# Will this change to a Trainium2 kernel pass its check?

The kernel runs 3 model parts in a row (loftr, citri, dsdec) on the 8 cores of one Trainium2 chip. It is written with Tile and Bass and kept as a source tree under src/, which a build step joins into one file. The check builds it, runs it in the instruction-level simulator with the race detector on, and compares the outputs with a reference. The source before the change passes.

## The change

~~~diff
--- a/src/common/arena.py
+++ b/src/common/arena.py
@@ -14,7 +14,7 @@
     ("ident", [128, 128], BF), ("ones5", [128, 128], BF), ("ones10", [128, 128], BF), ("ones11", [128, 128], BF),
     ("e0", [128, 182], BF), ("edge", [128, 4], F32), ("eps", [128, 2], F32), ("brow", [128, 4, 512], BF),
     ("vr1", [8, 128], BF), ("vr1b", [20, 128], BF), ("vc1", [128, 28], F32), ("vr2", [88, 128], BF), ("vr2b", [57, 128], BF), ("vc2", [128, 145], F32),
-    ("vr3", [32, 128], BF), ("vc3", [128, 32], F32), ("turn", [64, 64], BF), ("gc", [6, 512], BF), ("cs", [64, 2], F32), ("csb", [64, 2], BF),
+    ("vr3", [32, 128], BF), ("vc3", [128, 32], F32), ("turn", [64, 64], BF), ("dbgt", [2, 72], BF), ("gc", [6, 512], BF), ("cs", [64, 2], F32), ("csb", [64, 2], BF),
 ]
 ACT1 = [
     ("x", [128, 2, 512], BF), ("xh", [128, 2, 512], BF), ("st1", [128, 2, 6], F32), ("mv1", [128, 2, 2], F32), ("rs1", [128, 2], F32),
--- a/src/common/exchange.py
+++ b/src/common/exchange.py
@@ -65,4 +65,18 @@
     order = mybir.DependencyInfo(mybir.DependencyClass.Sync, mybir.DependencyReason.DATA)
     k.tc.add_manual_dep(store.ins, send.ins.name, order, reason="behind the send")
     k.tc.no_sync_barrier()
+def debug(k, dbg, loc):
+    pool = k.nc.gpsimd
+    for arm in pool.switch_core_id(n=CHIP_ARMS):
+        rank = arm.logical % 8
+        if rank:
+            pool.remote_sem_update(remote_sem=dbg[rank], local_sem=loc, **target(arm, 0))
+            pool.wait_ge(loc, engines(arm))
+            for j in range(1, 8):
+                pool.nop().then_inc(dbg[j], engines(BY_CORE[j]))
+def debug_wait(k, dbg, engine, e):
+    for j in range(1, 8):
+        engine.wait_ge(dbg[j], engines(BY_CORE[j]))
+        c = 4 * j + 32 * e
+        engine.dma_start(out=k.a.dbgt[:, c:c + 4], in_=k.a.dbgt[:, 64:68]).then_inc(k.small[4], 16)
 
--- a/src/schedule.py
+++ b/src/schedule.py
@@ -15,7 +15,7 @@
     return k.tc.tile_critical(name=f"section{i}", done=done)
 def first(k):
     with section(k, 0, "01234567", "ident ones5 ones10 ones11 e0 eps edge x vr1 vr1b brow vc1 xh st1 mv1 rs1 hT neg ek kk vv qT sn sd wk wv wq wo "
-                 "vr2 vr2b vc2 gl vr3 gc csb", (0, 4, k.a.ssend[:])):
+                 "vr2 vr2b vc2 gl vr3 gc csb dbgt", (0, 4, k.a.ssend[:])):
         load.start(k)
         n = consts.fixed(k, START)
         k.nc.tensor.wait_ge(k.dve, 1)
@@ -35,13 +35,20 @@
         n = consts.means(k, n)
         n = state.blank(k, n)
         consts.warm(k, 3, 24)
+        k.nc.vector.memset(k.a.dbgt[:], 0.0).then_inc(k.dve, 1)
+        n = n._replace(dve=n.dve + 1)
+        k.dbg = [[k.tc.alloc_semaphore(f"dbg{e}_{j}", fresh=True) for j in range(8)] for e in range(2)]
+        k.loc = [k.tc.alloc_semaphore(f"dloc{e}") for e in range(2)]
+        k.nc.gpsimd.wait_ge(k.mark[0], 4)
+        exchange.debug(k, k.dbg[0], k.loc[0])
         close(k, n, k.fin[0])
     return n
 def second(k, n):
     a = k.a
     with section(k, 1, "01234567", "ident e0 ones5 ones10 eps edge sall sn sd qT neg mixT x brow wo x1b mu1 c1 c1q rs2 h2 gb1 vc1 vc2 diag wmup hid1 wmdown wup "
-                 "wdown wsq wex y0c y0o vr3 vc3 csb cs turn ub mu2 c2 c2q rs3 gb2 hid2 wq3 wkv wuk lat0 lat1 lat2 lat3 lat4 lat5 rot qs qpad latz PT",
+                 "wdown wsq wex y0c y0o vr3 vc3 csb cs turn ub mu2 c2 c2q rs3 gb2 hid2 wq3 wkv wuk lat0 lat1 lat2 lat3 lat4 lat5 rot qs qpad latz PT dbgt",
                  (11, 1, a.h3[:])):
+        exchange.debug_wait(k, k.dbg[0], k.nc.sync, 0)
         stream.behind(k, 1)
         n = load3.columns(k, n)
         n = mlp.bias(k, n)
@@ -79,9 +86,12 @@
         close(k, n, k.fin[7])
     k.tc.no_sync_barrier()
     ffn.parts(k, n)
-    with section(k, 8, "01234567", "ident ones5 y0o vc2 hid2 precv wdown yT ysum ysb wsq wuk wukT lat0 lat1 lat2 latT", (1, 3, a.e2s[:])):
+    with section(k, 8, "01234567", "ident ones5 y0o vc2 hid2 precv wdown yT ysum ysb wsq wuk wukT lat0 lat1 lat2 latT dbgt", (1, 3, a.e2s[:])):
         n = ffn.down(k, n)
         n = gate.squeeze(k, n, k.mark[1])
+        k.nc.gpsimd.wait_ge(k.mark[1], 3)
+        exchange.debug(k, k.dbg[1], k.loc[1])
+        exchange.debug_wait(k, k.dbg[1], k.nc.sync, 1)
         n = cache.keys(k, n)
         n = cache.latents(k, n, 0, ((3, 5, 7), (4, 6, 1)), ((k.act, n.act), (k.dve, n.dve)))
         consts.warm(k, 0, 20)
~~~

## Review

The diff adds debug and debug_wait, a dbgt tile, new semaphores and waits on k.mark inside first and in section 8. Starting from the hunks in src/schedule.py: what does first set up, and which increments, engines and counts stand ahead of the added lines?

~~~text
$ cat -n src/schedule.py | sed -n '1,75p'
1	from src.citri import conv, ffn, gate
2	from src.citri import load as load2
3	from src.citri import norm as norm2
4	from src.citri import out as out2
5	from src.common import consts, exchange, softmax, stream
6	from src.common.kernel import CLOSERS, START, close
7	from src.dsdec import attend, cache, final, latent
8	from src.dsdec import ffn as ffn3
9	from src.dsdec import load as load3
10	from src.dsdec import query as query3
11	from src.dsdec.config import SCALE
12	from src.loftr import kv, load, mlp, norm, oproj, out, query, state
13	def section(k, i, banks, names, *ready, rows=None):
14	    done = {(k.fin[i], CLOSERS): k.a.pick(names, banks) + ([rows[:, :]] if rows else [])} | {(k.mark[m], value): [tensor] for m, value, tensor in ready}
15	    return k.tc.tile_critical(name=f"section{i}", done=done)
16	def first(k):
17	    with section(k, 0, "01234567", "ident ones5 ones10 ones11 e0 eps edge x vr1 vr1b brow vc1 xh st1 mv1 rs1 hT neg ek kk vv qT sn sd wk wv wq wo "
18	                 "vr2 vr2b vc2 gl vr3 gc csb", (0, 4, k.a.ssend[:])):
19	        load.start(k)
20	        n = consts.fixed(k, START)
21	        k.nc.tensor.wait_ge(k.dve, 1)
22	        consts.warm(k, 3, 60)
23	        n = h = norm.first(k, n)
24	        n = p = kv.project(k, n, 0, h)
25	        n = h = norm.second(k, n)
26	        n = kv.counts(k, n)
27	        n = kv.activate(k, n, 0, p.pe)
28	        n = p = kv.project(k, n, 1, h)
29	        n = kv.activate(k, n, 1, p.pe)
30	        n = kv.state(k, n, k.mark[0])
31	        n = query.project(k, n)
32	        n = load2.taps(k, n)
33	        n = load2.columns(k, n)
34	        n = load.columns(k, n)
35	        n = consts.means(k, n)
36	        n = state.blank(k, n)
37	        consts.warm(k, 3, 24)
38	        close(k, n, k.fin[0])
39	    return n
40	def second(k, n):
41	    a = k.a
42	    with section(k, 1, "01234567", "ident e0 ones5 ones10 eps edge sall sn sd qT neg mixT x brow wo x1b mu1 c1 c1q rs2 h2 gb1 vc1 vc2 diag wmup hid1 wmdown wup "
43	                 "wdown wsq wex y0c y0o vr3 vc3 csb cs turn ub mu2 c2 c2q rs3 gb2 hid2 wq3 wkv wuk lat0 lat1 lat2 lat3 lat4 lat5 rot qs qpad latz PT",
44	                 (11, 1, a.h3[:])):
45	        stream.behind(k, 1)
46	        n = load3.columns(k, n)
47	        n = mlp.bias(k, n)
48	        n = norm2.bias(k, n)
49	        n = conv.diagonals(k, n, range(8))
50	        n = state.total(k, n)
51	        n = query.mix(k, n)
52	        n = o = oproj.run(k, n)
53	        n = mlp.norm(k, n)
54	        n = mlp.up(k, n)
55	        n = load3.turn(k, n)
56	        n = mlp.down(k, n)
57	        stream.run(k, load.WMUP, load.weights(k, "w_mup", "w_mdown"))
58	        stream.run(k, load2.WUP, load2.second(k, o.pe))
59	        n = conv.edges(k, n)
60	        load3.latent(k)
61	        n = c = conv.run(k, n)
62	        n = r = out.turn(k, n)
63	        n = load3.blank(k, n)
64	        n = norm2.run(k, n, c.pe)
65	        k.nc.vector.wait_ge(k.dve, n.dve)
66	        k.nc.vector.nop().then_inc(k.mark[11], 1)
67	        n = ffn.up(k, n, True)
68	        stream.run(k, load3.WQ, load3.second(k))
69	        close(k, n, k.fin[1])
70	    k.tc.no_sync_barrier()
71	    return n, r
72	def half(k, n, r):
73	    a = k.a
74	    ffn.pair(k)
75	    with section(k, 7, "01234567", "y0r gb2 h3p hidp psend wup wdown"):
~~~

first ends with consts.warm and close, and second starts with stream.behind; mark[0] is declared with value 4 on ssend in line 18. The added calls sit in src/common/exchange.py, named by the diff. How do the existing remote updates there take their semaphores, what does target or engines yield, and which engine issues the sends?

~~~text
$ cat -n src/common/exchange.py | sed -n '1,69p'
1	from concourse import mybir
2	from concourse.libnrt import ArmIdentity
3	from concourse.replica_groups import get_dma_mask_from_physical
4	CHIP_ARMS = 128
5	EVERY = [list(range(8))]
6	def broadcast(tc, *moves):
7	    with tc.collective(replica_groups=EVERY, shared_outs=[dst for dst, _, _ in moves], sems=len(moves)) as cc:
8	        incs = [cc.remote_dma_broadcast_einops(dst, src, remote_sem=recv, **pattern) for (dst, src, pattern), recv in zip(moves, cc.sems)]
9	        for (dst, _, _), recv, inc in zip(moves, cc.sems, incs):
10	            cc.wait_inc(recv, inc, acquire=[dst])
11	        return cc.last_trigger
12	GATHER = dict(repeat="R p f -> S p R f")
13	ARMS = 128
14	EVERY = [list(range(8))]
15	def broadcast(tc, *moves):
16	    with tc.collective(replica_groups=EVERY, shared_outs=[dst for dst, _, _ in moves], sems=len(moves)) as cc:
17	        incs = [cc.remote_dma_broadcast_einops(dst, src, remote_sem=recv, **pattern) for (dst, src, pattern), recv in zip(moves, cc.sems)]
18	        for (dst, _, _), recv, inc in zip(moves, cc.sems, incs):
19	            cc.wait_inc(recv, inc, acquire=[dst])
20	        return cc.last_trigger
21	GATHER = dict(repeat="R p f -> S p R f")
22	def target(arm, rank, arms):
23	    pa = arms[arm.logical - arm.logical % 8 + rank]
24	    return dict(pid=pa.pnc, routing_id=pa.rid, dma_engine_mask=get_dma_mask_from_physical(arm.pa.phys, pa.phys))
25	ARMS = [ArmIdentity(k, n=CHIP_ARMS) for k in range(CHIP_ARMS)]
26	BY_CORE = {arm.logical: arm for arm in ARMS}
27	def target(arm, rank):
28	    pa = BY_CORE[arm.logical - arm.logical % 8 + rank].pa
29	    return dict(pid=pa.pnc, routing_id=pa.rid, dma_engine_mask=get_dma_mask_from_physical(arm.pa.phys, pa.phys))
30	def engines(arm, rank=0):
31	    return bin(target(arm, rank)["dma_engine_mask"]).count("1")
32	def arrivals(count):
33	    (total,) = {sum(engines(BY_CORE[c + r]) for r in range(1, 8)) for c in range(0, CHIP_ARMS, 8)}
34	    return total * count
35	def to_rank0(k, places, ready, far, sent, ends=()):
36	    pool = k.nc.gpsimd
37	    for arm in pool.switch_core_id(n=CHIP_ARMS):
38	        rank = arm.logical % 8
39	        if rank:
40	            for sem, value in ready:
41	                pool.wait_ge(sem, value)
42	            for dst, src in places[rank]:
43	                pool.remote_dma(dst, src, remote_sem=far, local_sem=sent, **target(arm, 0))
44	            pool.nop().then_inc(far, arrivals(len(places[rank])))
45	            for sem, count in ends:
46	                pool.wait_ge(sem, engines(arm) * count)
47	def to_partner(k, credit, ready, count, dst, src, there):
48	    pool = k.nc.gpsimd
49	    for arm in pool.switch_core_id(n=CHIP_ARMS):
50	        other = target(arm, arm.logical % 8 ^ 1)
51	        assert engines(arm, arm.logical % 8 ^ 1) == 16
52	        if credit:
53	            pool.remote_sem_update(remote_sem=credit, local_sem=k.sent[3], **other)
54	            pool.wait_ge(credit, 16)
55	        pool.wait_ge(ready, count)
56	        pool.remote_dma(dst, src, remote_sem=there, local_sem=k.sent[3], **other)
57	def landed(k, every, far, count, own, mark):
58	    sp = k.nc.sync
59	    sp.clobber_nop([sp.lower_ap(every[:, :])])
60	    for sem, value in ((far, arrivals(count)), own):
61	        sp.wait_ge(sem, value)
62	    sp.nop().then_inc(mark, 1)
63	def store(k, every, out, send):
64	    store = k.nc.sync.dma_start(out=out[:, :], in_=every[:, :], cond=k.nc.sync.partition_id() == 0, max_dma_last_dim=512)
65	    order = mybir.DependencyInfo(mybir.DependencyClass.Sync, mybir.DependencyReason.DATA)
66	    k.tc.add_manual_dep(store.ins, send.ins.name, order, reason="behind the send")
67	    k.tc.no_sync_barrier()
~~~

target and engines derive a DMA engine mask between two cores (lines 27-31), and to_partner waits for 16 on credit after a remote_sem_update; remote sends come from gpsimd. debug_wait adds k.small[4] increments and close, CLOSERS come from src/common/kernel.py by line 6 of schedule.py. How are k.small, k.mark, k.fin allocated, and what does close signal?

~~~text
$ cat -n src/common/kernel.py | sed -n '1,80p'
1	from collections import namedtuple
2	from src.common.arena import Arena
3	from src.common.ops import BF
4	Counts = namedtuple("Counts", "pe act dve pool")
5	START = Counts(0, 0, 0, 0)
6	RING = 8
7	class Kernel:
8	    def __init__(self, tc, ins, outs):
9	        self.tc, self.nc, self.ins, self.outs = tc, tc.nc, ins, outs
10	        self.a = Arena(tc.nc)
11	        self.pe, self.act, self.dve, self.pool = (tc.alloc_semaphore(f"at_{n}") for n in Counts._fields)
12	        self.ring = [tc.alloc_semaphore(f"ring{i}") for i in range(RING)]
13	        self.go = tc.alloc_semaphore("go")
14	        self.small = [tc.alloc_semaphore(f"small{i}") for i in range(13)]
15	        self.fin = [tc.alloc_semaphore(f"fin{i}") for i in range(10)]
16	        self.far = [tc.alloc_semaphore(f"far{i}", fresh=True) for i in range(3)]
17	        self.sent = [tc.alloc_semaphore(f"sent{i}") for i in range(4)]
18	        self.credit, *self.pair = (tc.alloc_semaphore(f"pair{i}", fresh=True) for i in range(3))
19	        self.own = [tc.alloc_semaphore(f"own{i}") for i in range(2)]
20	        self.y0 = tc.nc.dram_tensor("y0_every", [1280, 512], BF)
21	        self.y1 = tc.nc.dram_tensor("y1_every", [1024, 1024], BF)
22	        self.mark = [tc.alloc_semaphore(f"mark{i}") for i in range(14)]
23	def close(k, n, fin):
24	    nc = k.nc
25	    for engine, sem, count in ((nc.tensor, k.pe, n.pe), (nc.scalar, k.act, n.act), (nc.vector, k.dve, n.dve), (nc.gpsimd, k.pool, n.pool)):
26	        engine.wait_ge(sem, count)
27	        engine.nop().then_inc(fin, 1)
28	CLOSERS = 4
~~~

Lines read so far show debug_wait adding seven increments of 16 to k.small[4] per use, and gpsimd waiting on k.mark[0] and k.mark[1] in src/schedule.py, just ahead of the debug calls. Following those names from the diff: which lines of src/ increment or wait on any k.small semaphore, on mark[0] or on mark[1], and who shares index 4?

~~~text
$ grep -rnE 'small\b|mark\[[01]\]|k\.mark|, mark\b|dma_small|def (state|squeeze|start|columns|behind)\(' src
src/citri/gate.py:5:def squeeze(k, n, mark):
src/citri/ffn.py:7:    with k.tc.tile_critical(name="pair", done={(k.mark[7], 1): [k.a.h3[:], k.a.h3p[:]]}):
src/citri/ffn.py:8:        exchange.to_partner(k, k.credit, k.mark[11], 1, k.a.h3p[:], k.a.h3[:], k.pair[0])
src/citri/ffn.py:9:        k.nc.gpsimd.nop().then_inc(k.mark[7], 1)
src/citri/ffn.py:12:    with k.tc.tile_critical(name="parts", done={(k.mark[12], 1): [k.a.psend[:], k.a.precv[:]]}):
src/citri/ffn.py:14:        k.nc.gpsimd.nop().then_inc(k.mark[12], 1)
src/citri/load.py:9:    consts.rows(k.nc.sync, k.small[1], k.a.vr2, [k.ins["citri_taps0"]])
src/citri/load.py:10:    consts.rows(k.nc.sync, k.small[2], k.a.vr2b, [k.ins["citri_" + v] for v in ("g_a0", "b_a0", "b_up0", "b_down0", "b_sq0", "b_ex0", "ls0")])
src/citri/load.py:12:    k.nc.tensor.wait_ge(k.small[1], 16)
src/citri/load.py:15:def columns(k, n):
src/citri/load.py:16:    k.nc.tensor.wait_ge(k.small[2], 112)
src/schedule.py:14:    done = {(k.fin[i], CLOSERS): k.a.pick(names, banks) + ([rows[:, :]] if rows else [])} | {(k.mark[m], value): [tensor] for m, value, tensor in ready}
src/schedule.py:30:        n = kv.state(k, n, k.mark[0])
src/schedule.py:66:        k.nc.vector.nop().then_inc(k.mark[11], 1)
src/schedule.py:84:        n = gate.squeeze(k, n, k.mark[1])
src/schedule.py:101:        n = q = query3.project(k, n, k.mark[2])
src/schedule.py:102:        n = query3.absorb(k, n, k.mark[3])
src/schedule.py:104:        n = cache.latents(k, n, 3, ((2, 3, 4), (5, 6, 0)), ((k.act, q.act), (k.dve, q.dve), (k.mark[2], 1), (k.mark[3], 2)))
src/schedule.py:119:        n = latent.run(k, n, k.small[10])
src/schedule.py:134:        n = attend.context(k, n, k.small[10])
src/schedule.py:135:        n = attend.mix(k, n, k.mark[4])
src/schedule.py:146:    with k.tc.tile_critical(name="rows", done={(k.mark[10], 1): [k.y0[:, :], k.a.y0r[:]]}):
src/schedule.py:148:        k.nc.gpsimd.nop().then_inc(k.mark[10], 1)
src/schedule.py:152:    with k.tc.tile_critical(name="rows", done={(k.mark[13], 1): [k.y1[:, :], k.a.y1r[:]]}):
src/schedule.py:154:        k.nc.gpsimd.nop().then_inc(k.mark[13], 1)
src/schedule.py:156:    with k.tc.tile_critical(name="landed", done={(k.mark[8], 1): [k.y0[:, :], k.a.y0r[:]]}):
src/schedule.py:158:        exchange.landed(k, k.y0, k.far[0], 3, (k.own[0], 48), k.mark[8])
src/schedule.py:162:        n = ffn3.oproj(k, n, k.mark[5])
src/schedule.py:164:        exchange.landed(k, k.y1, k.far[1], 2, (k.own[1], 32), k.mark[9])
src/schedule.py:172:        n = ffn3.gate(k, n, k.mark[6])
src/common/stream.py:16:def behind(k, i):
src/common/consts.py:32:    engine.dma_start(out=k.a.edge[:], in_=masks[bass.ds(pid, 1), :, :].rearrange("o p f -> (o p) f")).then_inc(k.small[4], 16)
src/common/exchange.py:57:def landed(k, every, far, count, own, mark):
src/common/kernel.py:14:        self.small = [tc.alloc_semaphore(f"small{i}") for i in range(13)]
src/loftr/norm.py:7:    nc.vector.wait_ge(k.small[5 + t], (16, 48)[t])
src/loftr/norm.py:38:    nc.tensor.wait_ge(k.small[0], 32)
src/loftr/query.py:8:    nc.tensor.wait_ge(k.small[7], 96)
src/loftr/kv.py:7:    for i, (w, sem, bank) in enumerate(((a.wk, k.small[8], KEYS[t]), (a.wv, k.small[9], VALUES[t]))):
src/loftr/kv.py:18:    k.nc.vector.wait_ge(k.small[4], 16)
src/loftr/kv.py:34:    nc.scalar.wait_ge(k.small[4], 16)
(66 lines in all)
~~~

k.small[4] is incremented at src/common/consts.py:32 for the edge load and waited for at src/loftr/kv.py:18 and 34 with 16; the list was cut at 40 of 66 lines, so it is not complete. Hazards named: new small[4] increments meeting those waits, the mark[0] and mark[1] waits blocking gpsimd, dbgt memory and its section order, and loc or dbg counts. Who increments mark[0], and after which small[4] waits, in kv.py?

~~~text
$ cat -n src/loftr/kv.py | sed -n '1,75p'
1	from src.common.ops import AF, OP
2	from src.loftr.config import TILES
3	KEYS, VALUES = (2, 3), (6, 7)
4	def project(k, n, t, h):
5	    nc, a = k.nc, k.a
6	    first, m = TILES[t]
7	    for i, (w, sem, bank) in enumerate(((a.wk, k.small[8], KEYS[t]), (a.wv, k.small[9], VALUES[t]))):
8	        out = a.f32(bank)[:m, :]
9	        nc.tensor.wait_ge(sem, 32)
10	        nc.tensor.matmul(out, a.e0[:, 0:m], a.brow[:, i, :], start=True, stop=False)
11	        for b in range(4):
12	            if i == 0:
13	                nc.tensor.wait_ge(*((k.act, h.act - (3, 1)[t] + b) if b < 2 else (k.dve, h.dve - (3, 1)[t] + b - 2)))
14	            ins = nc.tensor.matmul(out, a.hT[:, b, first:first + m], w[:, b, :], start=False, stop=b == 3)
15	        ins.then_inc(k.pe, 1)
16	    return n._replace(pe=n.pe + 2)
17	def counts(k, n):
18	    k.nc.vector.wait_ge(k.small[4], 16)
19	    for t, (first, m) in enumerate(TILES):
20	        k.nc.vector.tensor_copy(k.a.vv[:m, t, :, 64:65], k.a.edge[:m, t:t + 1].unsqueeze(1).broadcast_to([m, 4, 1])).then_inc(k.dve, 1)
21	    return n._replace(dve=n.dve + 2)
22	def activate(k, n, t, pe):
23	    nc, a = k.nc, k.a
24	    first, m = TILES[t]
25	    p = a.f32(KEYS[t])[:m, :]
26	    nc.vector.wait_ge(k.pe, pe - 1)
27	    nc.vector.tensor_scalar(a.neg[:m, t, :], p, 0.0, None, OP.min).then_inc(k.dve, 1)
28	    nc.scalar.wait_ge(k.dve, n.dve + 1)
29	    nc.scalar.activation(out=a.ek[:m, t, :], in_=a.neg[:m, t, :], func=AF.Exp).then_inc(k.act, 1)
30	    nc.vector.wait_ge(k.act, n.act + 1)
31	    nc.vector.scalar_tensor_tensor(a.kk[:m, t, :], p, 0.0, a.ek[:m, t, :], OP.max, OP.add).then_inc(k.dve, 1)
32	    v = a.f32(VALUES[t])[:m, :].rearrange("p (g c) -> p g c", g=4)
33	    mask = a.edge[:m, t:t + 1]
34	    nc.scalar.wait_ge(k.small[4], 16)
35	    nc.scalar.wait_ge(k.pe, pe)
36	    nc.scalar.activation(out=a.vv[:m, t, :, 0:64], in_=v[:, :, 0:64], func=AF.Copy, scale=mask).then_inc(k.act, 1)
37	    nc.scalar.activation(out=a.vv[:m, t, :, 65:129], in_=v[:, :, 64:128], func=AF.Copy, scale=mask).then_inc(k.act, 1)
38	    return n._replace(act=n.act + 3, dve=n.dve + 2)
39	def state(k, n, mark):
40	    nc, a = k.nc, k.a
41	    nc.tensor.wait_ge(k.dve, n.dve)
42	    nc.tensor.wait_ge(k.act, n.act)
43	    for h in range(2):
44	        for g in (2 * h, 2 * h + 1):
45	            out = a.f32(h)[:, (g % 2) * 129:(g % 2) * 129 + 129]
46	            for t, (first, m) in enumerate(TILES):
47	                ins = nc.tensor.matmul(out, a.kk[:m, t, g * 128:g * 128 + 128], a.vv[:m, t, g, :], start=t == 0, stop=t == 1)
48	        ins.then_inc(k.pe, 1)
49	        p = a.f32(h)[:, 0:258].rearrange("p (g c) -> p g c", g=2)
50	        nc.scalar.wait_ge(k.pe, n.pe + h + 1)
51	        nc.scalar.activation(out=a.ssend[0:64, 2 * h:2 * h + 2, :], in_=p[0:64, :, 0:65], func=AF.Copy).then_inc(mark, 1)
52	        nc.vector.wait_ge(k.pe, n.pe + h + 1)
53	        nc.vector.tensor_copy(a.ssend[64:128, 2 * h:2 * h + 2, :], p[64:128, :, 64:129]).then_inc(mark, 1)
54	    return n._replace(pe=n.pe + 2)
~~~

Following the printed grep line src/common/consts.py:32, the edge load is an incrementer of k.small[4] in section 0. Which engine issues it, which other loads or increments share that semaphore in consts, and what do fixed, means and warm leave ahead of the added memset and gpsimd wait?

~~~text
$ cat -n src/common/consts.py | sed -n '1,75p'
1	import concourse.bass as bass
2	import numpy as np
3	from src.common.ops import AF, OP
4	from src.loftr.config import ROWS
5	def fixed(k, n):
6	    nc, a = k.nc, k.a
7	    for t, v in ((a.ones5[:], 1 / 512), (a.brow[:], 0.0), (a.e0[:], 0.0)):
8	        nc.vector.memset(t, v).then_inc(k.dve, 1)
9	    nc.vector.wait_ge(k.dve, n.dve + 3)
10	    for t, v in ((a.e0[0:1, :], 1.0), (a.eps[:, 0:1], 1e-5), (a.eps[:, 1:2], 1e-6)):
11	        nc.vector.memset(t, v).then_inc(k.dve, 1)
12	    nc.gpsimd.memset(a.ident[:], 0.0).then_inc(k.pool, 1)
13	    nc.gpsimd.wait_ge(k.pool, n.pool + 1)
14	    nc.gpsimd.affine_select(out=a.ident[:], in_=a.ident[:], compare_op=OP.not_equal, fill=1.0, base=0, pattern=[[-1, 128]], channel_multiplier=1).then_inc(k.pool, 1)
15	    return n._replace(dve=n.dve + 6, pool=n.pool + 2)
16	def means(k, n):
17	    for t, v in ((k.a.ones10[:], 1 / 1024), (k.a.ones11[:], 1 / 2048)):
18	        k.nc.vector.memset(t, v).then_inc(k.dve, 1)
19	    return n._replace(dve=n.dve + 2)
20	def warm(k, bank, count):
21	    for i in range(count):
22	        k.nc.tensor.matmul(k.a.f32(bank)[:, 0:128], k.a.ones5[:], k.a.ones5[:], start=True, stop=True)
23	def edges(k, engine, pid):
24	    table = np.ones((8, 128, 4), np.float32)
25	    own = np.zeros(256, np.float32)
26	    for first, count, before, after in ROWS:
27	        own[first + before:first + count - after] = 1
28	    table[:, :, 0], table[:, :, 1] = own[:128], own[128:]
29	    table[0, :, 2] = 0
30	    table[7, :, 3] = 0
31	    masks = k.nc.inline_tensor(table, name="masks")
32	    engine.dma_start(out=k.a.edge[:], in_=masks[bass.ds(pid, 1), :, :].rearrange("o p f -> (o p) f")).then_inc(k.small[4], 16)
33	def rows(engine, sem, tile, vectors):
34	    at = 0
35	    for v in vectors:
36	        flat = v.rearrange("(r c) -> r c", c=128) if len(v.shape) == 1 else v.rearrange("j (b c) -> (j b) c", c=128)
37	        engine.dma_start(out=tile[at:at + flat.shape[0], :], in_=flat).then_inc(sem, 16)
38	        at += flat.shape[0]
39	def turn(k, n, rows, count, bank, out):
40	    nc, a = k.nc, k.a
41	    nc.tensor.transpose(a.bf(bank)[:, 0:count], rows[0:count, :], a.ident[0:count, 0:count]).then_inc(k.pe, 1)
42	    nc.scalar.wait_ge(k.pe, n.pe + 1)
43	    nc.scalar.activation(out=out, in_=a.bf(bank)[:, 0:count], func=AF.Copy).then_inc(k.act, 1)
44	    return n._replace(pe=n.pe + 1, act=n.act + 1)
~~~

Section 8 in the diff adds a gpsimd wait on k.mark[1] and a second debug_wait, and schedule.py:75 begins the sections between the two uses. What is the order of sections up to the end, which engine waits stand around section 8, and does the end of the file touch k.small or other counts that the added increments reach?

~~~text
$ cat -n src/schedule.py | sed -n '72,151p'
72	def half(k, n, r):
73	    a = k.a
74	    ffn.pair(k)
75	    with section(k, 7, "01234567", "y0r gb2 h3p hidp psend wup wdown"):
76	        n = ffn.up(k, n, False)
77	        n = out.copy(k, n, r.pe)
78	        n = ffn.partial(k, n)
79	        close(k, n, k.fin[7])
80	    k.tc.no_sync_barrier()
81	    ffn.parts(k, n)
82	    with section(k, 8, "01234567", "ident ones5 y0o vc2 hid2 precv wdown yT ysum ysb wsq wuk wukT lat0 lat1 lat2 latT", (1, 3, a.e2s[:])):
83	        n = ffn.down(k, n)
84	        n = gate.squeeze(k, n, k.mark[1])
85	        n = cache.keys(k, n)
86	        n = cache.latents(k, n, 0, ((3, 5, 7), (4, 6, 1)), ((k.act, n.act), (k.dve, n.dve)))
87	        consts.warm(k, 0, 20)
88	        close(k, n, k.fin[8])
89	    return n
90	def third(k, n):
91	    a = k.a
92	    with section(k, 2, "01234567", "ident ones5 eps e2r sq sqb vc2 gl wex x3f x3 yT y0o y1T y1r x3q xg vc3 r3 r3c ones10 wq3 wkv qn qr turn wukT rot latT rotT "
93	                 "wgate wupg lat3 lat4 lat5", (2, 1, a.kvs[:]), (3, 2, a.qs[:])):
94	        stream.behind(k, 2)
95	        stream.run(k, load3.WGATE, load3.third(k))
96	        n = gate.excite(k, n)
97	        consts.warm(k, 0, 16)
98	        n = gate.forward(k, n)
99	        n = query3.norm(k, n)
100	        n = load3.pads(k, n)
101	        n = q = query3.project(k, n, k.mark[2])
102	        n = query3.absorb(k, n, k.mark[3])
103	        n = o = out2.own(k, n)
104	        n = cache.latents(k, n, 3, ((2, 3, 4), (5, 6, 0)), ((k.act, q.act), (k.dve, q.dve), (k.mark[2], 1), (k.mark[3], 2)))
105	        n = cache.rotary(k, n, (7, 3, 5))
106	        n = out2.turn(k, n, o.dve)
107	        close(k, n, k.fin[2])
108	    return n
109	def fourth(k, n):
110	    with section(k, 3, "01234567", "ident eps qall qpad kvall latn lsq gc krt turn latT rotT latz P smx PT lat0 lat1 lat2 lat3 lat4 lat5 ctxT wuv0 wuv1 wuv2 wuv3 wo3 wupg fall", (4, 1, k.a.mixs[:])):
111	        stream.behind(k, 3)
112	        stream.run(k, load3.WUV, load3.fourth(k))
113	        n = p = attend.pack(k, n)
114	        n = final.blank(k, n)
115	        k.nc.tensor.wait_ge(k.act, p.act)
116	        k.nc.tensor.wait_ge(k.dve, p.dve)
117	        n = a = attend.scores(k, n, 0, 1)
118	        n = b = attend.scores(k, n, 1, 1)
119	        n = latent.run(k, n, k.small[10])
120	        k.nc.tensor.wait_ge(k.dve, n.dve)
121	        n = c = attend.scores(k, n, 0, 0)
122	        n = d = attend.scores(k, n, 1, 0)
123	        shifted = []
124	        for t, counts in enumerate(((a.pe, c.pe), (b.pe, d.pe))):
125	            n = softmax.shift(k, n, attend.spans(k, t), k.a.smx[:, t, :], SCALE, counts)
126	            shifted.append(n.dve)
127	        scaled = []
128	        for t in range(2):
129	            n = w = attend.weights(k, n, t, shifted[t])
130	            n = softmax.divide(k, n, k.a.P[:, t, :], k.a.smx[:, t, :], w.act)
131	            scaled.append(n.dve)
132	        for t in range(2):
133	            n = attend.turn(k, n, t, scaled[t])
134	        n = attend.context(k, n, k.small[10])
135	        n = attend.mix(k, n, k.mark[4])
136	        close(k, n, k.fin[3])
137	    return n
138	def run(k):
139	    n = first(k)
140	    state.gather(k)
141	    stream.release(k)
142	    n, r = second(k, n)
143	    n = half(k, n, r)
144	    gate.gather(k)
145	    stream.release(k)
146	    with k.tc.tile_critical(name="rows", done={(k.mark[10], 1): [k.y0[:, :], k.a.y0r[:]]}):
147	        out.send(k, k.y0, k.far[0], k.sent[0])
148	        k.nc.gpsimd.nop().then_inc(k.mark[10], 1)
149	    n = third(k, n)
150	    query3.scatter(k)
151	    stream.release(k)
~~~

mark[0] reaches 4 after two scalar and two vector increments in kv.state, behind the small[4] waits at kv.py:18 and 34, and warm adds no count; the end of schedule.py was cut off at line 151. run continues from stream.release at line 151. What follows to the end, and does anything there wait on small[4], clear semaphores or finish outstanding DMAs?

~~~text
$ cat -n src/schedule.py | sed -n '150,200p'
150	    query3.scatter(k)
151	    stream.release(k)
152	    with k.tc.tile_critical(name="rows", done={(k.mark[13], 1): [k.y1[:, :], k.a.y1r[:]]}):
153	        out2.send(k, k.y1, k.far[1], k.sent[1])
154	        k.nc.gpsimd.nop().then_inc(k.mark[13], 1)
155	    n = fourth(k, n)
156	    with k.tc.tile_critical(name="landed", done={(k.mark[8], 1): [k.y0[:, :], k.a.y0r[:]]}):
157	        out.keep(k, k.y0, k.own[0])
158	        exchange.landed(k, k.y0, k.far[0], 3, (k.own[0], 48), k.mark[8])
159	    sent = ffn3.gather_mix(k)
160	    exchange.store(k, k.y0, k.outs[0], sent)
161	    with section(k, 4, "4", "wo3 mixall y1r", (5, 1, k.a.os[:]), (9, 1, k.y1[:, :])):
162	        n = ffn3.oproj(k, n, k.mark[5])
163	        out2.keep(k, k.y1, k.own[1])
164	        exchange.landed(k, k.y1, k.far[1], 2, (k.own[1], 32), k.mark[9])
165	        close(k, n, k.fin[4])
166	    ffn3.gather_o(k)
167	    stream.release(k)
168	    with section(k, 5, "235", "oall x3 xn xnq vc3 xg2 ones11 eps r4 wgate wupg wdown3 gt ut tt", (6, 1, k.a.hid3[:])):
169	        stream.behind(k, 4)
170	        stream.run(k, load3.WDOWN, load3.sixth(k))
171	        n = ffn3.norm(k, n)
172	        n = ffn3.gate(k, n, k.mark[6])
173	        close(k, n, k.fin[5])
174	    sent = ffn3.gather_hidden(k)
175	    exchange.store(k, k.y1, k.outs[1], sent)
176	    with section(k, 6, "014", "hidall wdown3 fall fs xn y2T y2r ident"):
177	        n = d = ffn3.down(k, n)
178	        final.send(k, d)
179	        k.nc.gpsimd.wait_ge(k.sent[3], 48)
180	        n = final.total(k, n)
181	        close(k, n, k.fin[6])
182	    k.nc.scalar.dma_start(out=k.outs[2][:, :], in_=k.a.y2r[:])
~~~

The earlier list of k.small lines was cut at 40, so waiters of small[4] were not completely shown; the debug functions also wait inside gpsimd and sync sequences, and dbgt changes the arena. Which lines of lib/concourse define tile_critical, alloc_semaphore, fresh, remote_sem_update, switch_core_id, or the semaphore race check?

~~~text
$ grep -rnE 'def (tile_critical|alloc_semaphore|remote_sem_update|switch_core_id|no_sync_barrier|_critical\w*|free_semaphore\w*)|fresh' lib/concourse
(library or docs, not printed)
~~~

Lines 152-182 show no wait on small[4] and end in a scalar store; the grep pointed to lib/concourse/tile_rust.pyi 849 for tile_critical and 734 for alloc_semaphore, and the complete small[4] list stays open. From the section wrapper in schedule.py: does a critical section make each engine, sync included, wait for the previous done semaphores of its tiles before its first instruction?

~~~text
$ cat -n lib/concourse/tile_rust.pyi | sed -n '849,925p'
(library or docs, not printed)
~~~

The diff places dbgt inside the first table of src/common/arena.py, between turn and gc. The tile lists there decide memory: how are offsets assigned, aligned and bounded, which tables overlay each other, and does the extra row of 72 BF columns move a later tile onto memory that another live tile uses or over the limit?

~~~text
$ cat -n src/common/arena.py | sed -n '1,80p'
1	from src.common.ops import BF, F32
2	BASE, END = 16640, 229344
3	BANKS = 8
4	def lay(base, *items):
5	    out = {}
6	    for name, shape, dtype in items:
7	        size = 4 if dtype == F32 else 2
8	        for n in shape[1:]:
9	            size *= n
10	        out[name] = (base, shape, dtype)
11	        base += -(-size // 32) * 32
12	    return out, base
13	CONST = [
14	    ("ident", [128, 128], BF), ("ones5", [128, 128], BF), ("ones10", [128, 128], BF), ("ones11", [128, 128], BF),
15	    ("e0", [128, 182], BF), ("edge", [128, 4], F32), ("eps", [128, 2], F32), ("brow", [128, 4, 512], BF),
16	    ("vr1", [8, 128], BF), ("vr1b", [20, 128], BF), ("vc1", [128, 28], F32), ("vr2", [88, 128], BF), ("vr2b", [57, 128], BF), ("vc2", [128, 145], F32),
17	    ("vr3", [32, 128], BF), ("vc3", [128, 32], F32), ("turn", [64, 64], BF), ("gc", [6, 512], BF), ("cs", [64, 2], F32), ("csb", [64, 2], BF),
18	]
19	ACT1 = [
20	    ("x", [128, 2, 512], BF), ("xh", [128, 2, 512], BF), ("st1", [128, 2, 6], F32), ("mv1", [128, 2, 2], F32), ("rs1", [128, 2], F32),
21	    ("hT", [128, 4, 182], BF), ("neg", [128, 2, 512], F32), ("ek", [128, 2, 512], BF), ("kk", [128, 2, 512], BF), ("vv", [128, 2, 4, 129], BF),
22	    ("ssend", [128, 4, 65], BF), ("sall", [128, 8, 260], BF), ("sn", [128, 4, 128], BF), ("sd", [128, 4, 128], BF),
23	    ("qT", [128, 4, 182], BF), ("mixT", [128, 4, 182], BF), ("x1b", [128, 4, 182], BF), ("c1", [128, 4, 182], BF), ("c1q", [128, 4, 182], BF),
24	    ("mu1", [128, 182], F32), ("rs2", [128, 182], F32), ("h2", [128, 4, 183], BF), ("gb1", [128, 8], F32), ("hid1", [128, 8, 182], BF),
25	]
26	KEEP = [("y0c", [128, 4, 182], BF), ("y0o", [128, 4, 160], BF), ("y0r", [128, 2, 512], BF)]
27	ACT2 = [
28	    ("ub", [128, 8, 128], BF), ("c2", [128, 8, 128], BF), ("c2q", [128, 8, 128], BF), ("mu2", [128, 128], F32), ("rs3", [128, 128], F32), ("h3", [128, 8, 129], BF), ("gb2", [128, 8], F32), ("h3p", [128, 8, 129], BF),
29	    ("hid2", [128, 8, 128], BF), ("hidp", [128, 8, 128], BF), ("precv", [128, 8, 128], BF), ("yT", [128, 8, 128], BF), ("ysum", [128, 8], F32), ("ysb", [128, 8], BF),
30	    ("e2s", [128, 73], BF), ("e2r", [128, 8, 73], BF), ("sq", [128, 4], F32), ("sqb", [128, 1], BF), ("gl", [128, 3, 8], F32),
31	    ("y1T", [128, 8, 128], BF), ("y1r", [128, 1024], BF),
32	]
33	ACT3 = [
34	    ("x3f", [128, 8, 48], F32), ("x3", [128, 8, 48], BF), ("x3q", [128, 8, 48], BF), ("xg", [128, 16, 48], BF), ("r3", [128, 48], F32), ("r3c", [48, 1], F32),
35	    ("qn", [128, 2, 48], BF), ("qr", [64, 2, 48], BF), ("qs", [128, 8, 10, 6], BF), ("qall", [128, 8, 10, 6], BF), ("qpad", [128, 5, 6, 32], BF),
36	    ("kvs", [48, 72], BF), ("kvall", [6, 8, 72], BF), ("latn", [6, 576], BF), ("lsq", [6, 4], F32), ("latz", [128, 6, 512], BF), ("krt", [64, 6], BF),
37	    ("P", [96, 2, 513], BF), ("smx", [96, 2, 8], F32), ("PT", [128, 2, 5, 96], BF), ("ctxT", [128, 4, 96], BF),
38	    ("y2T", [128, 16, 48], BF), ("y2r", [48, 2048], BF), ("rotT", [64, 6, 513], BF),
39	]
40	PSEND = [("psend", [128, 8, 128], BF)]
41	ACT3B = [
42	    ("mixs", [128, 16, 6], BF), ("mixall", [128, 8, 96], BF), ("os", [128, 2, 48], BF), ("oall", [128, 8, 96], BF),
43	    ("xn", [128, 16, 48], F32), ("xnq", [128, 16, 48], BF), ("xg2", [128, 16, 48], BF), ("r4", [128, 48], F32),
44	    ("gt", [128, 3, 48], F32), ("tt", [128, 3, 48], F32), ("ut", [128, 3, 48], F32), ("hid3", [128, 3, 48], BF), ("fs", [128, 96], BF),
45	]
46	W1 = [("wk", [128, 4, 512], BF), ("wv", [128, 4, 512], BF), ("wq", [128, 4, 512], BF), ("wo", [128, 4, 512], BF)]
47	W1B = [("wdown", [128, 8, 1024], BF)]
48	W1C = [("wo3", [128, 16, 256], BF), ("hidall", [128, 8, 144], BF), ("fall", [128, 8, 96], BF)]
49	W2 = [("wmup", [128, 4, 1024], BF), ("wmdown", [128, 8, 512], BF)]
50	W2B = [("wgate", [128, 16, 384], BF)]
51	W3 = [("wup", [128, 8, 1024], BF)]
52	W3B = [(f"wuv{b}", [128, 2048], BF) for b in range(4)]
53	W4 = [("wupg", [128, 16, 384], BF)]
54	DIAG = [("diag", [128, 8, 11, 128], BF)]
55	DIAGB = [("latT", [128, 6, 4, 513], BF)]
56	OWN = [("wq3", [128, 16, 384], BF), ("wsq", [128, 8, 128], BF), ("wex", [128, 1024], BF), *((f"lat{b}", [128, 4, 512], BF) for b in range(6)), ("rot", [128, 6, 4, 64], BF),
57	       ("wkv", [128, 16, 72], BF), ("wuk", [128, 4, 2, 128], BF), ("wukT", [128, 2, 512], BF)]
58	LATE = [("wdown3", [128, 24, 256], BF)]
59	def plan():
60	    spots, marks = {}, {}
61	    def put(mark, base, items, room=None):
62	        got, end = lay(base, *items)
63	        assert room is None or end <= base + room, (mark, end - base, room)
64	        spots.update(got)
65	        marks[mark] = end
66	        return end
67	    a = put("const", BASE, CONST)
68	    b = max(put("act1", a, ACT1), put("act3", a, ACT3))
69	    put("psend", a, PSEND)
70	    c = put("keep", b, KEEP)
71	    d = put("act2", c, ACT2)
72	    put("act3b", c, ACT3B, 12832)
73	    e = put("w1", d, W1)
74	    put("w1b", d, W1B, e - d)
75	    put("w1c", d, W1C, e - d)
76	    f = put("w2", e, W2)
77	    put("w2b", e, W2B, f - e)
78	    h = put("w3", f, W3)
79	    put("w3b", f, W3B, h - f)
80	    f = put("w4", h, W4)
~~~

The stub at tile_rust.pyi:849-855 shows only a signature, so it did not show whether each engine waits at entry; arena.py lays CONST from 16640 in 32-byte steps, so dbgt gets 160 bytes of its own. What do the docs say on entry waits of a critical, and on semaphores with unawaited increments when the kernel ends? The complete small[4] waiters and gate.squeeze stay open.

~~~text
$ grep -rnE 'tile_critical|critical section|done=|[Ss]emaphore.*(clear|reset|end of|exit|close)|(clear|reset|exit|teardown|epilogue).*semaphore|outstanding|in flight at' docs
(library or docs, not printed)
~~~

The docs grep pointed to 02-tile.md: with done= the ordering is shared between Tile and the kernel (line 149). It did not show the treatment at kernel end. The complete small[4] list and gate.squeeze stay unread. Does the changed kernel hold on small[4]?

## Verdict

1. The change adds dbgt, remote updates to rank 0 in sections 0 and 8, and, through debug_wait, seven sync DMAs in each of sections 1 and 8 that each add 16 to k.small[4].
2. Memory: arena.py:4-12 gives dbgt its own bytes in CONST; later bases shift by 160 bytes (144 rounded up to 32). Destination columns 4-31 and 36-63 do not meet source columns 64-67. The bound stays open, likely met.
3. Blocking: kv.py:50-53 raises mark[0] to 4, so the first gpsimd wait ends. mark[1] should reach 3 (section 8 lists it), but gate.squeeze was not read. Ranks other than 0 feed their own dbg counts; rank 0 gets them remotely. No cycle was found.
4. Early meeting of small[4]: consts.py:32 adds 16, and kv.py:18 and 34 wait for 16. On rank 0 the dbg counts come from other cores, so just the section order through dbgt and fin[0] likely keeps the new DMAs behind those waits. Entry waits were not read, so this is open.
5. End: no wait for the new increments was seen; debug_wait has none, close waits for four engine counts, and schedule.py:176-182 waits for sent[3] instead. Whatever clears small[4] at the end is likely unordered with those increments. This weighs most and likely comes out as a semaphore race.

Forecast: semaphore race.

## The check

~~~text
tile_stack_loftr_citri_dsdec.py: 34 modules, 1519 lines
E   concourse.bass_interp.WorkerRaceCondition: Worker process crashed during simulation: 1 (exit code 1), 2 (exit code 1), 3 (exit code 1), 4 (exit code 1), 5 (exit code 1), 6 (exit code 1), 7 (exit code 1), 8 (exit code 1)
E   Worker 1 raised bass_rust.SemaphoreRace: Pool (I-8613) clears semaphore 118:small4 from 240 to 0 but is not ordered after these increments of it, which may then land after it:
E     SP (I-1738) (incremented it to 32)
E     SP (I-1740) (incremented it to 48)
E     SP (I-1742) (incremented it to 64)
E     SP (I-1744) (incremented it to 80)
E     SP (I-1746) (incremented it to 96)
E     SP (I-1748) (incremented it to 112)
E     SP (I-1750) (incremented it to 128)
E     SP (I-4913) (incremented it to 144)
E     SP (I-4915) (incremented it to 160)
E     SP (I-4917) (incremented it to 176)
E     SP (I-4919) (incremented it to 192)
E     SP (I-4921) (incremented it to 208)
E     SP (I-4923) (incremented it to 224)
E     SP (I-4925) (incremented it to 240)
E   (The other workers' errors are in this exception's `raised`, and on stderr.)
1 failed
~~~

## Finding the cause

The run answered that small[4] does not hold: the Pool clear from 240 to 0 is unordered after 14 SP increments. The printed message gives the error of worker 1 and leaves those of the other workers to stderr. Does check.log show the same semaphore for workers 2 to 8, or name another one such as dloc or dbg?

~~~text
$ grep -rnE 'SemaphoreRace|RaceCondition:|clears semaphore' check.log
30:bass_rust.SemaphoreRace: Pool (I-8613) clears semaphore 118:small4 from 240 to 0 but is not ordered after these increments of it, which may then land after it:
58:bass_rust.SemaphoreRace: Pool (I-8613) clears semaphore 118:small4 from 240 to 0 but is not ordered after these increments of it, which may then land after it:
86:bass_rust.SemaphoreRace: Pool (I-8613) clears semaphore 118:small4 from 240 to 0 but is not ordered after these increments of it, which may then land after it:
114:bass_rust.SemaphoreRace: Pool (I-8613) clears semaphore 118:small4 from 240 to 0 but is not ordered after these increments of it, which may then land after it:
142:bass_rust.SemaphoreRace: Pool (I-8613) clears semaphore 118:small4 from 240 to 0 but is not ordered after these increments of it, which may then land after it:
170:bass_rust.SemaphoreRace: Pool (I-8613) clears semaphore 118:small4 from 240 to 0 but is not ordered after these increments of it, which may then land after it:
198:bass_rust.SemaphoreRace: Pool (I-8613) clears semaphore 118:small4 from 240 to 0 but is not ordered after these increments of it, which may then land after it:
226:bass_rust.SemaphoreRace: Pool (I-8613) clears semaphore 118:small4 from 240 to 0 but is not ordered after these increments of it, which may then land after it:
254:E   concourse.bass_interp.WorkerRaceCondition: Worker process crashed during simulation: 1 (exit code 1), 2 (exit code 1), 3 (exit code 1), 4 (exit code 1), 5 (exit code 1), 6 (exit code 1), 7 (exit code 1), 8 (exit code 1)
255:E   Worker 1 raised bass_rust.SemaphoreRace: Pool (I-8613) clears semaphore 118:small4 from 240 to 0 but is not ordered after these increments of it, which may then land after it:
~~~

The message lists 14 SP increments from 32 to 240, after the 16 of the edge load, and the earlier list of small lines was cut at 40. Which lines of the changed src/ name small[4], small with a computed index, or sent[3], so that the complete count and the place for a closing wait are known?

~~~text
$ grep -rnE 'small\[(4|[a-z0-9]+ ?[-+]|[a-z])|k\.small\b[^[]|sent\[3\]' src
src/schedule.py:189:        k.nc.gpsimd.wait_ge(k.sent[3], 48)
src/common/consts.py:32:    engine.dma_start(out=k.a.edge[:], in_=masks[bass.ds(pid, 1), :, :].rearrange("o p f -> (o p) f")).then_inc(k.small[4], 16)
src/common/exchange.py:53:            pool.remote_sem_update(remote_sem=credit, local_sem=k.sent[3], **other)
src/common/exchange.py:56:        pool.remote_dma(dst, src, remote_sem=there, local_sem=k.sent[3], **other)
src/common/exchange.py:81:        engine.dma_start(out=k.a.dbgt[:, c:c + 4], in_=k.a.dbgt[:, 64:68]).then_inc(k.small[4], 16)
src/loftr/norm.py:7:    nc.vector.wait_ge(k.small[5 + t], (16, 48)[t])
src/loftr/kv.py:18:    k.nc.vector.wait_ge(k.small[4], 16)
src/loftr/kv.py:34:    nc.scalar.wait_ge(k.small[4], 16)
src/loftr/load.py:15:        sp.dma_start(out=a.x[first:first + n, tile, :], in_=x[bass.ds(at, n), :]).then_inc(k.small[5 + tile], 16)
~~~

check.log showed the same small4 error, Pool clearing from 240, in all eight tracebacks and no other semaphore in the lines that matched. The grep showed that small[4] is raised at consts.py:32 and exchange.py:81 and waited for with 16 at kv.py:18 and 34. Does one wait for the full 240, beside the sent[3] wait at schedule.py:189, order the Pool clear after those increments?

The message names the Pool clear of small4 from 240 to 0, unordered after 14 SP increments. exchange.py:81 starts a sync DMA with 16 on k.small[4], seven times in section 1 and seven in section 8: 16 from the edge load at consts.py:32, plus 7 times 16, plus 7 times 16, gives 240. The waits on it, kv.py:18 and 34, ask for 16 and so cover the edge load alone. debug_wait waits for dbg, before its DMAs, and close does not wait for small[4]; nothing orders Pool after the increments of the 14 DMAs when it clears the semaphore at the end. The then_inc in debug_wait set it off. The cure is a gpsimd wait for 240 in the last section.

~~~diff
--- a/src/schedule.py
+++ b/src/schedule.py
@@ -187,6 +187,7 @@
         n = d = ffn3.down(k, n)
         final.send(k, d)
         k.nc.gpsimd.wait_ge(k.sent[3], 48)
+        k.nc.gpsimd.wait_ge(k.small[4], 240)
         n = final.total(k, n)
         close(k, n, k.fin[6])
     k.nc.scalar.dma_start(out=k.outs[2][:, :], in_=k.a.y2r[:])
~~~

The check should likely pass: Pool then waits for all 240 counts before its clear, and the DMAs were issued in sections 1 and 8, so the wait in section 6 should not block. The remaining risk is a further error at the same end clear that the first one hid, such as on dbg or dloc.

~~~text
tile_stack_loftr_citri_dsdec.py: 34 modules, 1520 lines
Relative error of output 0 in the simulator: 2.718e-03
Relative error of output 1 in the simulator: 3.220e-03
Relative error of output 2 in the simulator: 4.538e-03
1 passed
~~~

## Why

In src/common/exchange.py, debug_wait starts seven DMAs on dbgt in each of sections 1 and 8, each adding 16 to k.small[4]. With the 16 of the edge load at src/common/consts.py:32 that makes 240, while the waits on it, src/loftr/kv.py:18 and 34, ask for 16. The run of the changed kernel raised SemaphoreRace: Pool's clear of small4 from 240 to 0 was not ordered after 14 SP increments. Adding a gpsimd wait for 240 in section 6 of src/schedule.py, and nothing else, made the check pass, which bears this out.

In these runs, small[4] held where a wait covered its whole count, 16 from the edge load before the change and 240 in the version that passed, and failed where the waits stopped at 16 while 14 later increments followed.

Read before the verdict: src/schedule.py:1-75, src/common/exchange.py:1-69, src/common/kernel.py:1-80, src/loftr/kv.py:1-75, src/common/consts.py:1-75, src/schedule.py:72-151, src/schedule.py:150-200, lib/concourse/tile_rust.pyi:849-925, src/common/arena.py:1-80.
